# Will this change to a Trainium2 kernel pass its check?

The kernel runs 3 model parts in a row (ast, owsm, falcon3) on the 8 cores of one Trainium2 chip. It is written with Tile and Bass and kept as a source tree under src/, which a build step joins into one file. The check builds it, runs it in the instruction-level simulator with the race detector on, and compares the outputs with a reference. The source before the change passes.

## The change

~~~diff
--- a/src/ast/layer.py
+++ b/src/ast/layer.py
@@ -37,7 +37,7 @@
     p.gather[l].share_keys(made_k)
     p.gather[l].share_values(project.values(k, p, l, h))
     k.sp.wait(p.gather[l].got_v.line.now())
-def run(k, prepare_next):
+def run(k, prepare_next, early):
     p, banks = k.ast, k.banks
     k.nc.scalar.preload_act_table_set(EXP)
     k.warm(8)
@@ -55,7 +55,7 @@
         k.warm(10)
         tail = block(k, p, l, made_q, prepare_next if l == 0 else lambda k: None)
         if l + 1 == LAYERS:
-            return finish(k, p, l, *tail)
+            return finish(k, p, l, *tail, early)
         made_q = following(k, p, l, *tail)
 def block(k, p, l, made_q, prepare):
     ticks = attention(k, p, l, made_q)
@@ -107,10 +107,14 @@
     share(k, p, l + 1, h, made_k)
     made_q.append(project.queries(k, p, l + 1, B, h[B]))
     return made_q
-def finish(k, p, l, down_a, hid_b):
+def finish(k, p, l, down_a, hid_b, early):
     x = [mlp.close(k, p, A, down_a, f"b_down{l}", k.owsm.own(A))]
-    down = down_project(k, p, l, B, hid_b, None)
+    ahead = early(k, x[A])
+    advance(ahead)
+    down = down_project(k, p, l, B, hid_b, lambda: advance(ahead, 2))
     k.stream.pump()
-    k.warm(4)
+    advance(ahead)
+    k.warm(3)
+    drive(ahead)
     return x + [mlp.close(k, p, B, down, f"b_down{l}", k.owsm.own(B))]
 
--- a/src/owsm/config.py
+++ b/src/owsm/config.py
@@ -5,10 +5,11 @@
 HEADS, PAIRS, HIDDEN = 8, 4, 8
 SCALE = 0.125
 EXP, GELU, SILU = "natural_log_exp_and_others", "gelu_apprx_tanh_and_others", "silu_and_others"
-A, B, L = 0, 1, 2
-PIECES = (slice(3, 83), slice(83, 166), slice(0, 3))
-Q_COLS = (slice(3, 83), slice(83, 164), slice(2, 3))
-Q_PIECES = (slice(1, 81), slice(81, 162), slice(0, 1))
+A, B, H = 0, 1, 2
+COLS = (slice(3, 83), slice(83, 163))
+EDGE_COLS = (slice(0, 3), slice(163, 166))
+EDGE_QUERIES = slice(2, 4)
+Q_PIECES = (slice(1, 81), slice(81, 161), slice(0, 162, 161))
 QUERIES = (slice(0, 82), slice(82, 162))
 HALVES = (slice(0, 80), slice(80, 160))
 PAD, ROW = 8, 1296
--- a/src/owsm/enter.py
+++ b/src/owsm/enter.py
@@ -1,18 +1,21 @@
 from src.common import handout
 from src.owsm.config import A, B, HALO, TOKENS
-EDGES = ((slice(HALO, 2 * HALO), -1, slice(HALO + TOKENS, 2 * HALO + TOKENS)), (slice(TOKENS, TOKENS + HALO), 1, slice(0, HALO)))
+EDGES = ((slice(HALO, 2 * HALO), -1, slice(HALO, 2 * HALO)), (slice(TOKENS, TOKENS + HALO), 1, slice(0, HALO)))
 def share_edge(k, p, half, marks):
     gp, line, (cols, step, _) = k.nc.gpsimd, p.landing[half].line, EDGES[half]
     k.pool.wait(*marks)
     edge, dst = p.edges[half], p.landing[half].what
     k.pool.wait(k.pool.did(gp.tensor_copy(edge[:].rearrange("p c t -> p t c"), p.x[:, 0:6, cols])))
     k.exchange.send(lambda rank: [(rank % 4 ^ (rank + step) % 4, dst[:], edge[:], 0x1010, line)], {line: 2})
-def take_edge(k, p, half):
-    gp, box, cols = k.nc.gpsimd, p.landing[half], EDGES[half][2]
-    k.pool.wait(box.line.now())
-    src = box.what[:].rearrange("p c t -> p t c")
-    k.pool.did(gp.tensor_copy(p.x[:, 0:6, cols], src))
-    return k.pool.did(gp.tensor_copy(p.x[:, 6:8, cols], src[:, 0:2, :]))
+def take_edges(k, p):
+    gp = k.nc.gpsimd
+    for half in (A, B):
+        box, cols = p.landing[half], EDGES[half][2]
+        k.pool.wait(box.line.now())
+        src = box.what[:].rearrange("p c t -> p t c")
+        k.pool.did(gp.tensor_copy(p.xh[:, 0:6, cols], src))
+        mark = k.pool.did(gp.tensor_copy(p.xh[:, 6:8, cols], src[:, 0:2, :]))
+    return mark
 def repeat(k, p, half, marks):
     cols = slice(HALO + 80 * half, HALO + 80 * half + 80)
     k.dve.wait(*marks)
--- a/src/owsm/layer.py
+++ b/src/owsm/layer.py
@@ -2,7 +2,7 @@
 from src.common.kit import ACT
 from src.common.order import Ring, advance, drive
 from src.owsm import attend, combine, enter, loads, local
-from src.owsm.config import A, B, EPS, EXP, GELU, HALVES, HALO, HEADS, L, PIECES, Q_COLS, Q_PIECES, SCALE, SIDE, SILU, TOKENS, TURN
+from src.owsm.config import A, B, COLS, EDGE_QUERIES, EPS, EXP, GELU, H, HALVES, HALO, HEADS, Q_PIECES, SCALE, SIDE, SILU, TOKENS, TURN
 from src.owsm.plan import Plan, mask_table
 def begin(k, at):
     p = k.owsm = Plan(k, at)
@@ -16,41 +16,47 @@
     p.merge_conv.build(lambda j, c: p.vectors.col(f"merge{j}{c // 4}", c % 4), p.vectors.ready)
 class Normed:
     def __init__(self, k, p, piece, x_marks, bank):
-        self.marks, cols, vec = [], PIECES[piece], p.vectors
-        affines = [(p.ha.what[:, :, cols], p.ha, vec, "g_a", "b_a"), (p.hg.what[:, :, cols], p.hg, vec, "g_g", "b_g")]
-        self.steps = p.norms[piece % 2].steps(p.x[:, :, cols], x_marks, EPS, bank, affines, self.marks)
+        self.marks, vec = [], p.vectors
+        view = lambda whole, edges: edges[:] if piece == H else whole[:, :, COLS[piece]]
+        affines = [(view(p.ha.what, p.hah), p.ha, vec, "g_a", "b_a"), (view(p.hg.what, p.hgh), p.hg, vec, "g_g", "b_g")]
+        self.steps = p.norms[piece % 2].steps(view(p.x, p.xh), x_marks, EPS, bank, affines, self.marks)
     def end(self):
         drive(self.steps)
         return [[[m] for m in marks] for marks in self.marks]
+def keys(k, p, piece, h, bank):
+    mine = p.gather.my_k.claim(k.act)[:, :, HALVES[piece]]
+    part = (p.ha.what[:, :, COLS[piece]], h[0], mine)
+    return heads.features(k, k.stream["ow_w_k"], (p.vectors, "b_k"), [part], Ring([bank]), heads.copy(k), piece == B)[0]
+def early(k, x_marks):
+    p, banks = k.owsm, k.banks
+    enter.share_edge(k, p, A, x_marks)
+    p.h = [Normed(k, p, A, [enter.repeat(k, p, A, x_marks)], banks[7])]
+    for _ in range(3):
+        advance(p.h[A].steps)
+        yield
+    p.h[A] = p.h[A].end()
+    yield
+    p.made_k = keys(k, p, A, p.h[A], banks[4])
 def front(k, p, x_marks, wide):
-    vec, g, ha = p.vectors, p.gather, p.ha.what
+    vec, g, ha, h = p.vectors, p.gather, p.ha.what, p.h
     k.hand_over()
-    for half in (A, B):
-        enter.share_edge(k, p, half, x_marks[half])
-    ready = [enter.repeat(k, p, half, x_marks[half]) for half in (A, B)]
-    n = [Normed(k, p, A, [ready[A]], wide.next())]
-    advance(n[A].steps, 2)
-    n.append(Normed(k, p, B, [ready[B], enter.take_edge(k, p, A)], wide.next()))
-    advance(n[B].steps)
+    enter.share_edge(k, p, B, x_marks[B])
+    n = Normed(k, p, B, [enter.repeat(k, p, B, x_marks[B])], wide.next())
+    advance(n.steps)
     g.ones()
+    h.append(n.end())
     p.attention.q_scale = SCALE
     p.attention.blank()
-    h = [n[A].end()]
-    mine = g.my_k.claim(k.act)
-    keys = lambda piece, cols, last: heads.features(k, k.stream["ow_w_k"], (vec, "b_k"), [(ha[:, :, cols], h[piece][0], mine[:, :, HALVES[piece]])], wide, heads.copy(k), last)[0]
-    made_k = keys(A, slice(3, 83), False)
-    h.append(n[B].end())
-    g.share_keys(made_k + keys(B, slice(83, 163), True))
+    g.share_keys(p.made_k + keys(k, p, B, h[B], wide.next()))
     every = [m for piece in h for tile in piece[0] for m in tile]
     g.share_values(heads.values(k, k.stream["ow_w_v"], p.bv, ha[:, :, HALO : HALO + TOKENS], every, g, HEADS, wide, [k.stream["ow_bv"].landed]))
-    n.append(Normed(k, p, L, [enter.take_edge(k, p, B)], wide.next()))
-    h.append(n[L].end())
+    h.append(Normed(k, p, H, [enter.take_edges(k, p)], wide.next()).end())
     k.nc.scalar.preload_act_table_set(GELU)
-    u, squared = zip(*[local.normed_part(k, p, piece, h[piece][1], wide) for piece in (A, B, L)])
-    gate = [local.gate_part(k, p, piece, h[piece][1], wide, piece == L) for piece in (A, B, L)]
+    u, squared = zip(*[local.normed_part(k, p, piece, h[piece][1], wide) for piece in (A, B, H)])
+    gate = [local.gate_part(k, p, piece, h[piece][1], wide, piece == H) for piece in (A, B, H)]
     k.nc.scalar.preload_act_table_set(EXP)
     shared = local.share_sums(k, p, u, squared)
-    parts = [(ha[:, :, Q_COLS[piece]], h[piece][0], Q_PIECES[piece]) for piece in (A, B, L)]
+    parts = [(ha[:, :, COLS[i]], h[i][0], Q_PIECES[i]) for i in (A, B)] + [(p.hah[:, :, EDGE_QUERIES], h[H][0], Q_PIECES[H])]
     made_q = sum(heads.features(k, k.stream["ow_w_q"], (vec, "b_q"), parts, wide, heads.place(k, p.attention)), ())
     p.ha.used(k.pe.now())
     k.sp.wait(g.got_v.line.now())
@@ -127,7 +133,7 @@
     return [close(A), close(B)]
 def run(k, x_marks):
     p, banks = k.owsm, k.banks
-    u, gate, shared, made_q = front(k, p, x_marks, Ring(banks[0:6] + banks[7:8]))
+    u, gate, shared, made_q = front(k, p, x_marks, Ring(banks[1:6] + banks[7:8] + banks[0:1]))
     pair = middle(k, p, u, gate, shared, made_q)
     return back(k, p, pair, Ring(banks[2:8] + banks[0:2]))
 
--- a/src/owsm/local.py
+++ b/src/owsm/local.py
@@ -3,15 +3,26 @@
 from src.common.exchange import PARTNER
 from src.common.kit import ACT, ALU
 from src.owsm import combine
-from src.owsm.config import A, B, EPS, OWN, PIECES, Q_COLS, Q_PIECES, QUERIES, SIDE, SUMS, W
+from src.owsm.config import A, B, COLS, EDGE_COLS, EDGE_QUERIES, EPS, H, OWN, Q_PIECES, QUERIES, SIDE, SUMS, W
 def normed_part(k, p, piece, h, banks):
-    cols = PIECES[piece]
-    done, _ = mlp.hidden(k, k.stream["ow_w_in"], p.hg.what[:, :, cols], h, p.u[:, :, cols], banks, OWN, ACT.Gelu_apprx_tanh, (p.vectors, "b_in1"), first=4)
-    k.pool.wait(*done[0])
-    return done[0], [k.pool.did(k.nc.gpsimd.tensor_tensor(p.usq[:, :, cols], p.u[:, :, cols], p.u[:, :, cols], ALU.mult))]
+    block = k.stream["ow_w_in"]
+    if piece == H:
+        bank = banks.next()
+        ps = mlp.view(bank, k, OWN, 6)
+        p.vectors.add(ps, "b_in1", 0, OWN, True)
+        k.act.wait(k.pe.did(mlp.accumulate(k, ps, block.tile, p.hgh, h, first=4, start=False)))
+        done = [k.act.did(k.nc.scalar.activation(p.u[:, :, c], ps[:, :, 3 * i : 3 * i + 3], ACT.Gelu_apprx_tanh)) for i, c in enumerate(EDGE_COLS)]
+        bank.used(*done)
+        cols = EDGE_COLS
+    else:
+        cols = [COLS[piece]]
+        done = mlp.hidden(k, block, p.hg.what[:, :, cols[0]], h, p.u[:, :, cols[0]], banks, OWN, ACT.Gelu_apprx_tanh, (p.vectors, "b_in1"), first=4)[0][0]
+    k.pool.wait(*done)
+    return done, [k.pool.did(k.nc.gpsimd.tensor_tensor(p.usq[:, :, c], p.u[:, :, c], p.u[:, :, c], ALU.mult)) for c in cols]
 def gate_part(k, p, piece, h, banks, last):
     block = k.stream["ow_w_in"]
-    done, made = mlp.hidden(k, block, p.hg.what[:, :, Q_COLS[piece]], h, p.gate[:, :, Q_PIECES[piece]], banks, OWN, ACT.Gelu_apprx_tanh, (p.vectors, "b_in0"))
+    x = p.hgh[:, :, EDGE_QUERIES] if piece == H else p.hg.what[:, :, COLS[piece]]
+    done, made = mlp.hidden(k, block, x, h, p.gate[:, :, Q_PIECES[piece]], banks, OWN, ACT.Gelu_apprx_tanh, (p.vectors, "b_in0"))
     if last:
         block.released = made
         p.hg.used(made)
@@ -19,7 +30,7 @@
 def share_sums(k, p, u, squared):
     bank = k.banks[SUMS]
     ps = bank.claim(k.pe)[:, 0 : 2 * W]
-    parts = [(ps[:, lo + c.start : lo + c.stop], src[:, :, c], marks[i]) for lo, src, marks in ((0, p.u, u), (W, p.usq, squared)) for i, c in enumerate(PIECES)]
+    parts = [(ps[:, lo + c.start : lo + c.stop], src[:, :, c], marks[i]) for lo, src, marks in ((0, p.u, u), (W, p.usq, squared)) for c, i in ((COLS[A], A), (COLS[B], B), (EDGE_COLS[0], H), (EDGE_COLS[1], H))]
     k.dve.wait(norms.sums(k, parts))
     copied = k.dve.did(k.nc.vector.tensor_copy(p.my_sums[0:1, :], ps[0:1, :]))
     k.pool.wait(copied)
@@ -43,7 +54,7 @@
     for i in range(OWN):
         done = k.dve.did(nc.vector.tensor_scalar(p.ub[:, i, :], p.z16[:, i, :], p.vectors.col("g_s", i), p.vectors.col("b_s", i), ALU.mult, ALU.add))
     k.dve.wait(done, k.stream["ow_mask"].landed)
-    for edge in (slice(0, 3), slice(163, 166)):
+    for edge in EDGE_COLS:
         p.normed = k.dve.did(nc.vector.tensor_tensor(p.ub[:, :, edge], p.ub[:, :, edge], p.mask[:, edge].unsqueeze(1).to_broadcast([P, OWN, 3]), ALU.mult))
     yield
     gated, sent = [], []
--- a/src/owsm/plan.py
+++ b/src/owsm/plan.py
@@ -21,26 +21,28 @@
         self.landing = [Mailbox(k, f"ow_halo{h}", remote.take(f"ow_halo{h}", [P, HALO, 6])) for h in range(2)]
         self.their_sums = Mailbox(k, "ow_stat", remote.take("ow_stat", [P, 2 * W], F32))
         a = k.local("owsm")
-        self.edges = [a.take(f"ow_edge{h}", [P, HALO, 6]) for h in range(2)]
-        self.ha, self.hg = Slot(a.take("ow_ha", [P, D, W])), Slot(a.take("ow_hg", [P, D, W]))
+        self.xh, self.hah, self.hgh = (a.take(f"ow_{n}", [P, D, 6]) for n in ("xh", "hah", "hgh"))
         self.mix, self.mix_slot = a.take("ow_mix", [P, PAIRS, Q]), [Slot(None), Slot(None)]
-        self.gather = k.gather[0].open("ow", a, HEADS)
         self.u, self.usq = a.take("ow_u", [P, OWN, W]), a.take("ow_usq", [P, OWN, W])
         self.gate, self.gated = a.take("ow_gate", [P, OWN, Q]), a.take("ow_gated", [P, OWN, Q])
         self.my_sums = a.take("ow_mysum", [P, 2 * W], F32)
         self.sc, self.t = a.take("ow_sc", [P, 4, W], F32), a.take("ow_t", [P, OWN, W], F32)
-        self.z16 = a.take("ow_z16", [P, OWN, W])
-        self.ub = a.take("ow_ub", [P, OWN, W])
+        self.z16, self.ub = a.take("ow_z16", [P, OWN, W]), a.take("ow_ub", [P, OWN, W])
         self.pair = a.take("ow_pair", [P, 2 * OWN, Q])
+        self.halves = PairSum(k, a, remote, "ow_half", 2, [OWN, 82])
+        self.sums = PairSum(k, a, remote, "ow_sum", 4, [4, 80])
+        self.attention = Attention(k, a, "ow", HEADS, 82, Q)
+        late = Norm(k, a, "ow_norm1", D, 80)
+        a.top = max(a.top, k.arena.regions["ast"].top)
+        self.norms = [Norm(k, a, "ow_norm0", D, 80), late]
+        self.ha, self.hg = Slot(a.take("ow_ha", [P, D, W])), Slot(a.take("ow_hg", [P, D, W]))
+        self.edges = [a.take(f"ow_edge{h}", [P, HALO, 6]) for h in range(2)]
+        self.gather = k.gather[0].open("ow", a, HEADS)
         over = lambda name, low, i: k.arena.over(name, low.what, [P, 4, P], skip=1024 * i)
         self.rest = {(h, first): over(f"ow_brest{h}{first}", (self.ha, self.hg)[h], i) for h in range(2) for i, first in enumerate((0, 4))}
         self.z = k.arena.over("ow_z", self.hg.what, [P, 2 * OWN, TOKENS])
         self.x2 = k.arena.over("ow_x2", self.sc, [P, D, TOKENS], F32)
         self.hid = Slot(k.arena.over("ow_hid", self.u, [P, HIDDEN, TOKENS]))
-        self.norms = [Norm(k, a, f"ow_norm{h}", D, 84) for h in range(2)]
-        self.halves = PairSum(k, a, remote, "ow_half", 2, [OWN, 82])
-        self.sums = PairSum(k, a, remote, "ow_sum", 4, [4, 80])
-        self.attention = Attention(k, a, "ow", HEADS, 82, Q)
     def own(self, half):
         return self.x[:, 0:6, HALO + 80 * half : HALO + 80 * half + 80]
 def mask_table():
--- a/src/schedule.py
+++ b/src/schedule.py
@@ -29,7 +29,7 @@
         k.stream.pump()
         for loads in (first[4:], k.owsm.small, k.falcon3.small, second, k.owsm.order, falcon3.weights(k)):
             k.stream.append(loads)
-        x = ast.run(k, owsm.prepare)
+        x = ast.run(k, owsm.prepare, owsm.early)
         falcon3.prepare(k)
         y1 = owsm.run(k, x)
         falcon3.start(k, y1)
~~~

## Review

The change moves the first half of the owsm entry into the tail of the ast layer and reorders the memory plan. What does src/owsm/plan.py place, and in which order, before the change?

~~~text
$ cat -n src/owsm/plan.py | sed -n '1,60p'
1	import numpy as np
2	from src.common.arena import F32, P
3	from src.common.attention import Attention
4	from src.common.depthwise import Depthwise
5	from src.common.exchange import Mailbox
6	from src.common.norms import Norm
7	from src.common.order import Slot
8	from src.common.pairsum import PairSum
9	from src.common.vectors import Vectors
10	from src.owsm import loads
11	from src.owsm.config import D, HALO, HEADS, HIDDEN, OWN, PAIRS, Q, TOKENS, W
12	class Plan:
13	    def __init__(self, k, at):
14	        self.k = k
15	        fixed, remote = k.fixed, k.remote
16	        self.x = fixed.take("ow_x", [P, D, W])
17	        self.mask = fixed.take("ow_mask", [P, W], F32)
18	        self.bv = fixed.take("ow_bv", [P, HEADS * 64])
19	        self.conv, self.merge_conv = Depthwise(k, fixed, "ow_conv", 5, OWN), Depthwise(k, fixed, "ow_mconv", 3, 2 * OWN)
20	        self.vectors, self.late = (Vectors(k, fixed, f"ow{i}", v) for i, v in enumerate(loads.vectors(k, at)))
21	        self.landing = [Mailbox(k, f"ow_halo{h}", remote.take(f"ow_halo{h}", [P, HALO, 6])) for h in range(2)]
22	        self.their_sums = Mailbox(k, "ow_stat", remote.take("ow_stat", [P, 2 * W], F32))
23	        a = k.local("owsm")
24	        self.edges = [a.take(f"ow_edge{h}", [P, HALO, 6]) for h in range(2)]
25	        self.ha, self.hg = Slot(a.take("ow_ha", [P, D, W])), Slot(a.take("ow_hg", [P, D, W]))
26	        self.mix, self.mix_slot = a.take("ow_mix", [P, PAIRS, Q]), [Slot(None), Slot(None)]
27	        self.gather = k.gather[0].open("ow", a, HEADS)
28	        self.u, self.usq = a.take("ow_u", [P, OWN, W]), a.take("ow_usq", [P, OWN, W])
29	        self.gate, self.gated = a.take("ow_gate", [P, OWN, Q]), a.take("ow_gated", [P, OWN, Q])
30	        self.my_sums = a.take("ow_mysum", [P, 2 * W], F32)
31	        self.sc, self.t = a.take("ow_sc", [P, 4, W], F32), a.take("ow_t", [P, OWN, W], F32)
32	        self.z16 = a.take("ow_z16", [P, OWN, W])
33	        self.ub = a.take("ow_ub", [P, OWN, W])
34	        self.pair = a.take("ow_pair", [P, 2 * OWN, Q])
35	        over = lambda name, low, i: k.arena.over(name, low.what, [P, 4, P], skip=1024 * i)
36	        self.rest = {(h, first): over(f"ow_brest{h}{first}", (self.ha, self.hg)[h], i) for h in range(2) for i, first in enumerate((0, 4))}
37	        self.z = k.arena.over("ow_z", self.hg.what, [P, 2 * OWN, TOKENS])
38	        self.x2 = k.arena.over("ow_x2", self.sc, [P, D, TOKENS], F32)
39	        self.hid = Slot(k.arena.over("ow_hid", self.u, [P, HIDDEN, TOKENS]))
40	        self.norms = [Norm(k, a, f"ow_norm{h}", D, 84) for h in range(2)]
41	        self.halves = PairSum(k, a, remote, "ow_half", 2, [OWN, 82])
42	        self.sums = PairSum(k, a, remote, "ow_sum", 4, [4, 80])
43	        self.attention = Attention(k, a, "ow", HEADS, 82, Q)
44	    def own(self, half):
45	        return self.x[:, 0:6, HALO + 80 * half : HALO + 80 * half + 80]
46	def mask_table():
47	    token = TOKENS * np.arange(4)[:, None] - HALO + np.arange(W)[None, :]
48	    return ((token >= 0) & (token < 4 * TOKENS)).astype(np.float32)
~~~

The read showed the plan before the change: edges, ha and hg open the local owsm region, the norms come late in it. How are regions placed over each other, and what does a write to a.top do?

~~~text
$ cat -n src/common/arena.py | sed -n '1,80p'
1	from math import prod
2	from concourse import mybir
3	BF16, F32 = mybir.dt.bfloat16, mybir.dt.float32
4	P = 128
5	BANK = 512
6	class Region:
7	    def __init__(self, arena, start, size):
8	        self.arena, self.start, self.size, self.top = arena, start, size, 0
9	    def skip(self, size):
10	        at, self.top = self.start + self.top, self.top + -(-size // 32) * 32
11	        assert self.top <= self.size, (self.top, self.size)
12	        return at
13	    def take(self, name, shape, dtype=BF16):
14	        return self.arena.at(name, self.skip(prod(shape[1:]) * mybir.dt.size(dtype)), shape, dtype)
15	class Arena:
16	    def __init__(self, nc, total):
17	        self.nc, self.total = nc, total
18	        self.base = -(-nc.sbuf_base // 32) * 32
19	        self.slab = nc.alloc_sbuf_tensor("slab", [P, total // 4 + 8], F32)
20	        self.banks = [nc.alloc_psum_tensor(f"bank{i}", [P, BANK], F32) for i in range(8)]
21	        self.regions, self.offsets = {}, {}
22	    def at(self, name, offset, shape, dtype=BF16):
23	        assert offset + prod(shape[1:]) * mybir.dt.size(dtype) <= self.total, (name, offset, shape)
24	        tensor = self.nc.alloc_sbuf_tensor_at(name, list(shape), dtype, offset=self.base + offset)
25	        self.offsets[tensor.name] = offset
26	        return tensor
27	    def over(self, name, low, shape, dtype=BF16, skip=0):
28	        return self.at(name, self.offsets[low.name] + skip, shape, dtype)
29	    def region(self, name, start, size):
30	        assert start + size <= self.total
31	        self.regions[name] = Region(self, start, size)
32	        return self.regions[name]
~~~

In which order are the layers' memory plans and preparations made in src/schedule.py?

~~~text
$ cat -n src/schedule.py | sed -n '1,60p'
1	from concourse import mybir
2	from src.ast import layer as ast
3	from src.common.arena import P
4	from src.common.exchange import ARMS
5	from src.common.gather import Gather
6	from src.common.handout import Outputs
7	from src.common.kit import Kit
8	from src.falcon3 import layer as falcon3
9	from src.owsm import layer as owsm
10	from src.owsm.where import Where
11	RING, REMOTE, LOCAL, TOTAL = 91_744, 36_096, 57_728, 212_800
12	def run(tc, ins, outs):
13	    k = Kit(tc, ins, outs, TOTAL)
14	    nc = k.nc
15	    at = Where(nc)
16	    k.plan(RING, REMOTE, LOCAL)
17	    k.gather = [Gather(k, "even", 8), Gather(k, "odd", 6)]
18	    k.y1 = k.fixed.take("y1", [P, 8, 160])
19	    k.rows = Outputs(k, k.fixed, [o.shape for o in outs])
20	    k.exchange.enter()
21	    with tc.tile_critical(name="encoder"):
22	        k.constants()
23	        k.exchange.rouse(k.ones[:, 0:16], k.echo[:], k.ready)
24	        ast.begin(k)
25	        owsm.begin(k, at)
26	        falcon3.begin(k)
27	        first, second = ast.weights(k)
28	        k.stream.append(first[:4])
29	        k.stream.pump()
30	        for loads in (first[4:], k.owsm.small, k.falcon3.small, second, k.owsm.order, falcon3.weights(k)):
31	            k.stream.append(loads)
32	        x = ast.run(k, owsm.prepare)
33	        falcon3.prepare(k)
34	        y1 = owsm.run(k, x)
35	        falcon3.start(k, y1)
36	    with tc.tile_critical(name="falcon3", sync_engine=mybir.EngineType.Activation):
37	        falcon3.run(k)
38	        k.exchange.drain()
39	        k.pool.wait(k.exchange.roused.now())
40	        k.rows.arrived(k.sp, 0, 1)
41	        k.rows.arrived(k.pool, 2)
42	    tc.no_sync_barrier()
43	    for out, rows in zip(outs, k.rows.rows):
44	        nc.sync.dma_start(out[:, :], rows.landing[:, :], cond=at.first)
~~~

The plan alone does not show what the ast layer still uses at its tail. Which tiles, banks and engines does src/ast/layer.py use?

~~~text
$ cat -n src/ast/layer.py | sed -n '1,80p'
1	from src.ast import mlp, project
2	from src.ast.config import BANKS, EPS, EXP, HALVES, HEADS, HIDDEN, LAYERS, SCALE
3	from src.ast.enter import enter
4	from src.ast.plan import Plan, first_loads, loads
5	from src.common.order import Ring, advance, drive
6	A, B = 0, 1
7	def begin(k):
8	    p = k.ast = Plan(k)
9	    first, beside = first_loads(k, p)
10	    k.stream.beside(k.act, beside)
11	    k.stream.append(first)
12	    for gather in p.gather:
13	        gather.ones()
14	    p.attention.q_scale = 1.0
15	    p.attention.blank()
16	    return p
17	def weights(k):
18	    return [loads(k, k.ast, l) for l in range(LAYERS)]
19	class Normed:
20	    def __init__(self, k, p, half, x_marks, stage, l):
21	        self.marks, cols = [], HALVES[half]
22	        gain, bias = ("g_a", "b_a") if stage == "norm1" else ("g_m", "b_m")
23	        affine = (p.h.what[:, :, cols], p.h, p.vectors, f"{gain}{l}", f"{bias}{l}")
24	        self.steps = p.norms[half].steps(p.x[:, :, cols], x_marks, EPS, k.banks[BANKS[stage][half]], [affine], self.marks)
25	    def more(self, n=1):
26	        advance(self.steps, n)
27	    def end(self):
28	        drive(self.steps)
29	        return [[m] for m in self.marks[0]]
30	def attention(k, p, l, made_q):
31	    a, g, banks = p.attention, p.gather[l], k.banks
32	    a.open(kt=g.kt, v=g.v, mix=p.mix, mix_slot=p.mix_slot, banks=Ring(banks[0:4]), flips=banks[4], pvs=banks[5], general=Ring(banks[7:8]), queries=HALVES,
33	           k_marks=[[g.got_k.line.now(), *m] for m in made_q], v_marks=[g.got_v.line.now()], scale=SCALE, bias=None, group=HEADS)
34	    a.spare_keys(g.got_k.line.now())
35	    return a.steps([(half, head) for half in range(2) for head in range(HEADS)])
36	def share(k, p, l, h, made_k):
37	    p.gather[l].share_keys(made_k)
38	    p.gather[l].share_values(project.values(k, p, l, h))
39	    k.sp.wait(p.gather[l].got_v.line.now())
40	def run(k, prepare_next):
41	    p, banks = k.ast, k.banks
42	    k.nc.scalar.preload_act_table_set(EXP)
43	    k.warm(8)
44	    x = enter(k, p, Ring(banks[6:8]))
45	    p.vectors.turn(banks[4], *(k.stream[f"ast_rows{i}"].landed for i in range(2)))
46	    n = [Normed(k, p, half, x[half], "norm1", 0) for half in range(2)]
47	    drive(n[A].steps, n[B].steps)
48	    h = [one.end() for one in n]
49	    k.warm(5)
50	    made_k = [project.keys(k, p, 0, half, h[half]) for half in range(2)]
51	    share(k, p, 0, h, made_k[A] + made_k[B])
52	    made_q = [project.queries(k, p, 0, half, h[half]) for half in range(2)]
53	    for l in range(LAYERS):
54	        k.stream.pump()
55	        k.warm(10)
56	        tail = block(k, p, l, made_q, prepare_next if l == 0 else lambda k: None)
57	        if l + 1 == LAYERS:
58	            return finish(k, p, l, *tail)
59	        made_q = following(k, p, l, *tail)
60	def block(k, p, l, made_q, prepare):
61	    ticks = attention(k, p, l, made_q)
62	    advance(ticks, 12)
63	    o = [mlp.project(k, p, "o", l, A, p.mix[:, :, HALVES[A]], [p.attention.mixed[A]] * 3)]
64	    drive(ticks)
65	    p.attention.qt.used(k.pe.now())
66	    x = [mlp.close(k, p, A, o[A], f"b_o{l}")]
67	    n = [Normed(k, p, A, x[A], "norm2", l)]
68	    n[A].more()
69	    o.append(mlp.project(k, p, "o", l, B, p.mix[:, :, HALVES[B]], [p.attention.mixed[B]] * 3))
70	    for half in range(2):
71	        p.mix_slot[half].used(o[half][4])
72	    k.stream.pump()
73	    n[A].more()
74	    k.warm(7)
75	    h = [n[A].end()]
76	    hid = [mlp.up(k, p, l, A, h[A])]
77	    prepare(k)
78	    x.append(mlp.close(k, p, B, o[B], f"b_o{l}"))
79	    n.append(Normed(k, p, B, x[B], "norm2", l))
80	    n[B].more()
~~~

schedule.py showed LOCAL 57728, REMOTE 36096 and RING 91744. Where does the kit put fixed, remote, ring and local regions, and what does hand_over make engines wait for?

~~~text
$ cat -n src/common/kit.py | sed -n '1,80p'
1	from concourse import mybir
2	from src.common.arena import BF16, F32, P, Arena
3	from src.common.exchange import Exchange
4	from src.common.order import Bank, Lines
5	from src.common.stream import Stream
6	ACT = mybir.ActivationFunctionType
7	ALU = mybir.AluOpType
8	AX = mybir.AxisListType
9	class Kit:
10	    def __init__(self, tc, ins, outs, total):
11	        self.tc, self.nc, self.ins, self.outs = tc, tc.nc, ins, outs
12	        self.arena = Arena(tc.nc, total)
13	        self.exchange = Exchange(self)
14	        self.lines = Lines(tc)
15	        self.pe, self.act, self.dve, self.pool, self.sp = (getattr(self.lines, n) for n in ("pe", "act", "dve", "pool", "sp"))
16	        self.banks = [Bank(b) for b in self.arena.banks]
17	        self.spare = []
18	    def plan(self, ring, remote, local):
19	        a = self.arena
20	        self.stream = Stream(self, 0, ring)
21	        self.remote = a.region("remote", ring, remote)
22	        self.local = lambda name: a.region(name, ring + remote, local)
23	        self.fixed = a.region("fixed", ring + remote + local, a.total - ring - remote - local)
24	    def warm(self, n, bank=None):
25	        bank = bank or self.banks[5]
26	        out = bank.claim(self.pe)[:]
27	        self.pe.wait(self.ready)
28	        for _ in range(n):
29	            last = self.nc.tensor.matmul(out, lhsT=self.ones[:], rhs=self.ones[:, 0:1].to_broadcast([P, 512]), start=True, stop=True)
30	        bank.used(self.pe.did(last))
31	    def chores(self, n):
32	        for _ in range(min(n, len(self.spare))):
33	            self.spare.pop(0)()
34	    def hand_over(self):
35	        lines = (self.pe, self.act, self.dve, self.pool)
36	        for line in lines:
37	            line.wait(*(other.now() for other in lines))
38	        self.exchange.drain()
39	        left = self.pool.did(self.nc.gpsimd.memset(self.tick[:], 0.0))
40	        for line in lines:
41	            line.wait(left)
42	    def constants(self):
43	        nc, a, pool = self.nc, self.fixed, self.pool
44	        self.zero, self.tick, self.echo = (a.take(n, [P, 16]) for n in ("zero", "tick", "echo"))
45	        pool.did(nc.gpsimd.memset(self.zero[:], 0.0))
46	        self.ones, self.ident, self.anti = a.take("ones", [P, P]), a.take("ident", [P, P]), a.take("anti", [P, P])
47	        ones = pool.did(nc.gpsimd.memset(self.ones[:], 1.0))
48	        self.ones_row = a.take("ones_row", [1, P], F32)
49	        pool.did(nc.gpsimd.memset(self.ones_row[:], 1.0))
50	        self.eps = {}
51	        for eps in (1e-5, 1e-6):
52	            self.eps[eps] = a.take(f"eps{len(self.eps)}", [P, 1], F32)
53	            pool.did(nc.gpsimd.memset(self.eps[eps][:], eps))
54	        pool.wait(ones)
55	        pool.did(nc.gpsimd.affine_select(self.ident[:], self.ones[:], pattern=[[1, P]], compare_op=ALU.is_equal, fill=0.0, base=0, channel_multiplier=-1))
56	        self.ready = pool.did(nc.gpsimd.affine_select(self.anti[:], self.ones[:], pattern=[[1, P]], compare_op=ALU.is_equal, fill=0.0, base=-81, channel_multiplier=1))
~~~

The ast layer imports its Plan from src.ast.plan. Which tiles lie in the ast region, and in which order and size?

~~~text
$ cat -n src/ast/plan.py | sed -n '1,60p'
1	from src.ast.config import D, HALF, HEADS, HIDDEN, LAYERS, TILES_QK, TOKENS
2	from src.common.arena import F32, P
3	from src.common.attention import Attention
4	from src.common.norms import Norm
5	from src.common.order import Slot
6	from src.common.pairsum import PairSum
7	from src.common.vectors import Vectors
8	VECTORS = (("g_a", 6), ("b_a", 6), ("b_q", 3), ("b_k", 3), ("b_o", 6), ("g_m", 6), ("b_m", 6), ("b_up", 12), ("b_down", 6))
9	class Plan:
10	    def __init__(self, k):
11	        a, remote = k.local("ast"), k.remote
12	        self.x0 = a.take("ast_x0", [P, 2, 768])
13	        self.x = a.take("ast_x", [P, D, TOKENS], F32)
14	        self.bv = a.take("ast_bv", [P, LAYERS, HEADS * 64])
15	        self.h = Slot(a.take("ast_h", [P, D, TOKENS]))
16	        self.mix = a.take("ast_mix", [P, TILES_QK, TOKENS])
17	        self.mix_slot = [Slot(None), Slot(None)]
18	        self.hid = [Slot(a.take(f"ast_hid{h}", [P, HIDDEN, HALF])) for h in range(2)]
19	        self.gather = [k.gather[l].open(f"ast{l}", a, HEADS) for l in range(LAYERS)]
20	        self.norms = [Norm(k, a, f"ast_norm{h}", D, HALF) for h in range(2)]
21	        self.sums = PairSum(k, a, remote, "ast", 2, [D, HALF])
22	        self.attention = Attention(k, a, "ast", HEADS, HALF, TOKENS)
23	        self.vectors = Vectors(k, k.fixed, "ast", [([f"{n}{l}" for l in range(LAYERS)], k.ins[f"ast_{n}"][:, :].flatten(), c) for n, c in VECTORS])
24	def first_loads(k, p):
25	    x = k.ins["ast_x"][:, :].rearrange("(h p) d -> p h d", h=2)
26	    early, late = p.vectors.pieces[:6], p.vectors.pieces[6:]
27	    return [("ast_x0", p.x0, [((slice(0, HALF),), x)]), ("ast_rows1", p.vectors.rows, late)], [("ast_rows0", p.vectors.rows, early)]
28	def loads(k, p, l):
29	    def w(name, tiles, cols):
30	        return f"ast_w_{name}{l}", [P, tiles, cols], [((slice(None),), k.ins[f"ast_w_{name}"][l, :, :].rearrange("(t p) c -> p t c", p=P))]
31	    bias = [("ast_bv", p.bv, [((slice(None),), k.ins["ast_b_v"][:, :].unsqueeze(0).to_broadcast([P, LAYERS, HEADS * 64]))])]
32	    return [w("k", D, 384), *(bias if l == 0 else []), w("v", D, 384), w("q", D, 384), w("o", 3, 768), w("up", D, 1536), w("down", HIDDEN, 768)]
~~~

The owsm plan builds two Norm tiles and the change shrinks them to 80 columns. What does Norm place and in which steps, engines and banks does it run?

~~~text
$ cat -n src/common/norms.py | sed -n '1,80p'
1	from src.common.arena import BF16, F32, P
2	from src.common.kit import ACT, ALU
3	from src.common.order import Slot
4	SHARES, FEW = "dadpdadp", 8
5	class Norm:
6	    def __init__(self, k, a, name, tiles, cols):
7	        self.k, self.tiles, self.most = k, tiles, cols
8	        self.xb, self.sq = Slot(a.take(f"{name}_xb", [P, tiles, cols])), Slot(a.take(f"{name}_sq", [P, tiles, cols]))
9	        self.t, self.sc = Slot(a.take(f"{name}_t", [P, tiles, cols], F32)), Slot(a.take(f"{name}_sc", [P, 4, cols], F32))
10	    def steps(self, x, ready, eps, bank, affines, marks):
11	        k, nc, tiles, n = self.k, self.k.nc, self.tiles, x.shape[2]
12	        sq, rounded = self.sq.claim(k.pool, k.dve)[:, :, 0:n], ready
13	        xb = x
14	        if x.dtype == F32:
15	            xb = self.xb.claim(k.act)[:, :, 0:n]
16	            k.act.wait(*ready)
17	            rounded = [k.act.did(nc.scalar.copy(xb, x))]
18	        squared, cut = [], tiles * 5 // 8
19	        for line, engine, part in ((k.dve, nc.vector, slice(0, cut)), (k.pool, nc.gpsimd, slice(cut, tiles))):
20	            line.wait(*rounded)
21	            squared.append(line.did(engine.tensor_tensor(sq[:, part, :], xb[:, part, :], xb[:, part, :], ALU.mult)))
22	        yield
23	        ps = bank.claim(k.pe)
24	        total, squares = ps[:, 0:n], ps[:, n : 2 * n]
25	        summed = sums(k, ((total, xb, rounded), (squares, sq, squared)))
26	        self.xb.used(summed)
27	        self.sq.used(summed)
28	        yield
29	        k.dve.wait(summed)
30	        sc = self.sc.claim(k.dve)
31	        mean, rstd, averaged, inverted = deviation(k, total, squares, tiles * P, eps, sc, n, bank)
32	        yield
33	        t = self.t.claim(k.dve)[:, :, 0:n]
34	        wide = [P, tiles, n]
35	        k.dve.wait(averaged, *ready)
36	        centered = k.dve.did(nc.vector.tensor_tensor(t, x, mean.unsqueeze(1).to_broadcast(wide), ALU.subtract))
37	        yield
38	        k.dve.wait(inverted, centered)
39	        z = self.xb.claim(k.dve)[:, :, 0:n]
40	        scaled = k.dve.did(nc.vector.tensor_tensor(z, t, rstd.unsqueeze(1).to_broadcast(wide), ALU.mult))
41	        self.sc.used(scaled)
42	        self.t.used(scaled)
43	        yield
44	        for out, slot, vectors, gain, bias in affines:
45	            marks.append(self.affine(out, slot, z, scaled, vectors, gain, bias))
46	            yield
47	    def affine(self, out, slot, z, scaled, vectors, gain, bias):
48	        k, nc, n = self.k, self.k.nc, self.tiles
49	        if z.shape[2] <= FEW:
50	            slot.claim(k.dve)
51	            k.dve.wait(scaled, vectors.ready)
52	            wide = lambda key: vectors.cols_of(key).unsqueeze(2).to_broadcast([P, n, z.shape[2]])
53	            k.dve.wait(k.dve.did(nc.vector.tensor_tensor(out, z, wide(gain), ALU.mult)))
54	            done = [k.dve.did(nc.vector.tensor_tensor(out, out, wide(bias), ALU.add))] * n
55	            self.xb.used(done[0])
56	            return done
57	        slot.claim(k.dve, k.act, k.pool)
58	        for line in (k.dve, k.act, k.pool):
59	            line.wait(scaled, vectors.ready)
60	        done = []
61	        for i in range(n):
62	            g, b, o, x = vectors.col(gain, i), vectors.col(bias, i), out[:, i, :], z[:, i, :]
63	            if SHARES[i % 8] == "a":
64	                done.append(k.act.did(nc.scalar.activation(o, x, ACT.Identity, scale=g, bias=b)))
65	            else:
66	                line, engine = (k.dve, nc.vector) if SHARES[i % 8] == "d" else (k.pool, nc.gpsimd)
67	                done.append(line.did(engine.tensor_scalar(o, x, g, b, ALU.mult, ALU.add)))
68	        self.xb.used(*done[-5:])
69	        return done
70	def sums(k, parts):
71	    k.pe.wait(k.ready)
72	    first = True
73	    for out, src, marks in parts:
74	        k.pe.wait(*marks)
75	        for t in range(src.shape[1]):
76	            last = k.nc.tensor.matmul(out, lhsT=k.ones[:], rhs=src[:, t, :], start=first, stop=(t == src.shape[1] - 1), skip_group_check=True)
77	            first = False
78	    return k.pe.did(last)
79	def deviation(k, total, squares, d, eps, sc, n, bank=None):
80	    nc = k.nc
~~~

Hazards: local bytes shared with the ast layer, size of the local region, banks 7 and 4 busy at the ast tail, my_k of the gather, the halo message sent before hand_over, the xh edge semantics. What does the gather hold?

~~~text
$ cat -n src/common/gather.py | sed -n '1,80p'
1	from src.common.arena import BF16, P
2	from src.common.attention import HEAD, WIDE
3	from src.common.exchange import Mailbox
4	from src.common.order import Slot
5	PEERS = ((1, 0x1111), (2, 0x2222), (3, 0x4444), (0, 0x8888))
6	TOKENS = 160
7	class Gather:
8	    def __init__(self, k, name, heads):
9	        self.k, self.name = k, name
10	        self.k_at, self.v_at = k.remote.skip(4 * heads // 2 * TOKENS * 2), k.remote.skip(5 * heads * WIDE * 2)
11	        self.got_k, self.got_v = Mailbox(k, f"{name}_k", None), Mailbox(k, f"{name}_v", None)
12	        self.sent_k, self.sent_v = k.exchange.line(f"{name}_sent_k"), k.exchange.line(f"{name}_sent_v")
13	    def open(self, name, a, heads):
14	        return Share(self, name, a, heads)
15	class Share:
16	    def __init__(self, gather, name, a, heads):
17	        self.k, self.gather, at = gather.k, gather, gather.k.arena.at
18	        self.got_k, self.got_v = gather.got_k, gather.got_v
19	        self.kt = at(f"{name}_kt", gather.k_at, [P, 4, heads // 2, TOKENS], BF16)
20	        self.v = at(f"{name}_v", gather.v_at, [P, 5, heads, WIDE], BF16)
21	        self.my_k = Slot(a.take(f"{name}_myk", [P, heads // 2, TOKENS]))
22	        self.my_v = Slot(a.take(f"{name}_myv", [P, 2, heads, WIDE]))
23	    def ones(self):
24	        k, v = self.k, self.my_v.what
25	        k.pool.did(k.nc.gpsimd.memset(v[:, 0, :, :], 1.0))
26	        self.filled = k.pool.did(k.nc.gpsimd.memset(v[0:32, 1, :, :], 1.0))
27	    def share_keys(self, marks):
28	        k, line, kt, mine = self.k, self.got_k.line, self.kt, self.my_k.what
29	        k.pool.wait(*marks)
30	        moves = lambda rank: [(j, kt[:, rank % 4, :, :], mine[:], mask, line) for j, mask in PEERS]
31	        self.my_k.used(k.exchange.send(moves, {line: 16}, self.gather.sent_k))
32	    def share_values(self, marks):
33	        k, line, v, mine = self.k, self.got_v.line, self.v, self.my_v.what
34	        k.pool.wait(*marks)
35	        def moves(rank):
36	            g = rank % 4
37	            for j, mask in PEERS:
38	                yield j, v[:, g, :, :], mine[:, 0, :, :], mask, line
39	                yield j, v[32 * g : 32 * g + 32, 4, :, :], mine[0:32, 1, :, :], mask, line
40	        self.my_v.used(k.exchange.send(moves, {line: 32}, self.gather.sent_v))
~~~

The read of the ast layer named BANKS without its values. Which banks and dimensions does the config file of ast give?

~~~text
$ grep -rnE = src/ast/config.py
1:LAYERS, EPS = 2, 1e-5
2:D, TOKENS, HALF = 6, 160, 80
3:HEADS, TILES_QK, HIDDEN = 6, 3, 12
4:SCALE = 0.125
5:EXP, GELU = "natural_log_exp_and_others", "gelu_apprx_tanh_and_others"
6:BANKS = {"norm1": (7, 3), "k": (4, 5), "v": (1, 2), "q": (6, 7), "o": (6, 0), "norm2": (6, 3), "up": ((1, 2), (1, 2)), "down": (6, 0)}
7:HALVES = (slice(0, 80), slice(80, 160))
~~~

Which values do D, OWN, HALO, W, Q, SUMS and TURN have in the owsm config?

~~~text
$ grep -rnE = src/owsm/config.py
1:EPS = 1e-5
2:D, TOKENS, HALO = 8, 160, 3
3:W, Q = TOKENS + 2 * HALO, TOKENS + 2
4:OWN = 4
5:HEADS, PAIRS, HIDDEN = 8, 4, 8
6:SCALE = 0.125
7:EXP, GELU, SILU = "natural_log_exp_and_others", "gelu_apprx_tanh_and_others", "silu_and_others"
8:A, B, L = 0, 1, 2
9:PIECES = (slice(3, 83), slice(83, 166), slice(0, 3))
10:Q_COLS = (slice(3, 83), slice(83, 164), slice(2, 3))
11:Q_PIECES = (slice(1, 81), slice(81, 162), slice(0, 1))
12:QUERIES = (slice(0, 82), slice(82, 162))
13:HALVES = (slice(0, 80), slice(80, 160))
14:PAD, ROW = 8, 1296
15:SUMS, SIDE, TURN = 6, 6, 7
~~~

The plan takes PairSum tiles from local and remote memory. Which sizes does PairSum take, and in which way does it send, count and receive?

~~~text
$ cat -n src/common/pairsum.py | sed -n '1,60p'
1	from src.common.arena import P
2	from src.common.exchange import ACROSS, Mailbox, PARTNER
3	from src.common.order import Slot
4	class PairSum:
5	    def __init__(self, k, local, remote, name, channels, shape):
6	        self.k, self.turn, (self.tiles, self.most) = k, [0] * channels, shape
7	        both = [[f"{name}{c}{i}" for i in range(2)] for c in range(channels)]
8	        self.mine = [[Slot(local.take(f"{n}_mine", [P, self.tiles * self.most])) for n in row] for row in both]
9	        self.sent = [[k.exchange.line(f"{n}_sent") for n in row] for row in both]
10	        self.theirs = [[Mailbox(k, n, remote.take(f"{n}_theirs", [P, self.tiles * self.most])) for n in row] for row in both]
11	    def send(self, channel, partial, marks, n=None):
12	        k, turn = self.k, self.turn[channel] % 2
13	        self.turn[channel] += 1
14	        slot, box = self.mine[channel][turn], self.theirs[channel][turn]
15	        size = self.tiles * (n or self.most)
16	        mine, theirs = slot.claim(k.act)[:, 0:size], box.what[:, 0:size]
17	        k.act.wait(*marks)
18	        copied = k.act.did(k.nc.scalar.copy(mine.rearrange("p (t c) -> p t c", t=self.tiles), partial))
19	        k.pool.wait(copied)
20	        slot.used(k.exchange.send(lambda rank: [(PARTNER, theirs, mine, ACROSS, box.line)], {box.line: 8}, self.sent[channel][turn]))
21	        return box, copied
22	    def add(self, box, out, n=None):
23	        self.k.pe.wait(box.line.now())
24	        theirs = box.what[:, 0 : self.tiles * (n or self.most)].rearrange("p (t c) -> p t c", t=self.tiles)
25	        return self.k.nc.tensor.matmul(out, lhsT=self.k.ident[:], rhs=theirs, start=False, stop=True, skip_group_check=True)
~~~

Both plans take an Attention. Which tiles does Attention place, and what does blank write?

~~~text
$ cat -n src/common/attention.py | sed -n '1,50p'
1	from src.common.arena import BF16, F32, P
2	from src.common.kit import ACT, ALU, AX
3	from src.common.order import Ring, Slot
4	TILES, HEAD, WIDE = 5, 64, 66
5	class Attention:
6	    def __init__(self, k, a, name, heads, nq, queries):
7	        self.k, self.heads = k, heads
8	        self.top = Ring([Slot(a.take(f"{name}_top{i}", [P, nq])) for i in range(2)])
9	        self.neg = Ring([Slot(a.take(f"{name}_neg{i}", [P, 1], F32)) for i in range(2)])
10	        self.diag = Ring([Slot(a.take(f"{name}_diag{i}", [P, nq])) for i in range(2)])
11	        self.qt = Slot(a.take(f"{name}_qt", [P, heads, queries]))
12	        self.prob = Ring([Slot(a.take(f"{name}_prob{i}", [P, TILES, nq])) for i in range(3)])
13	        self.rest = Slot(a.take(f"{name}_rest", [P, heads // 2, P]))
14	        self.over = Ring([Slot(a.take(f"{name}_over{i}", [P, heads], F32)) for i in range(2)])
15	        self.rows = Ring([Slot(a.take(f"{name}_rows{i}", [P, heads * HEAD])) for i in range(2)])
16	    def blank(self):
17	        k, pool = self.k, self.k.pool
18	        self.blanked = [pool.did(k.nc.gpsimd.memset(s.what[:], 0.0)) for s in (self.qt, *self.diag.slots)]
19	    def place(self, out, cols):
20	        k, qt = self.k, self.qt.claim(self.k.act, self.k.dve)
21	        k.act.wait(*self.blanked)
22	        k.dve.wait(*self.blanked)
23	        even = k.act.did(k.nc.scalar.activation(qt[0:64, 0 : self.heads : 2, cols], out[0:64], ACT.Copy, scale=self.q_scale))
24	        odd = k.dve.did(k.nc.vector.tensor_scalar(qt[64:128, 1 : self.heads : 2, cols], out[64:128], self.q_scale, None, ALU.mult))
25	        return even, odd
26	    def open(self, **given):
27	        self.__dict__.update(given)
28	        self.mixed, self.later = [[], []], []
29	    def spare_keys(self, *marks):
30	        k = self.k
31	        rest = self.rest.claim(k.pool)
32	        k.pool.wait(*marks)
33	        src = self.kt[:, :, :, P:160].rearrange("p s h c -> p h s c")
34	        self.rest_mark = k.pool.did(k.nc.gpsimd.tensor_copy(rest[:].rearrange("p h (s c) -> p h s c", s=4), src))
35	    def scores(self, u):
36	        k, head, half = self.k, u.head, u.half
37	        cols = self.queries[half]
38	        nq = u.nq = cols.stop - cols.start
39	        hp = head // 2
40	        u.bank = self.banks.next()
41	        u.st = u.bank.claim(k.pe)[:, 0 : TILES * nq].rearrange("p (t q) -> p t q", t=TILES)
42	        k.pe.wait(*self.k_marks[half])
43	        for t in range(TILES):
44	            if t == 4:
45	                k.pe.wait(self.rest_mark)
46	            keys = self.kt[:, t, hp, 0:P] if t < 4 else self.rest.what[:, hp, :]
47	            last = k.nc.tensor.matmul(u.st[:, t, :], lhsT=keys, rhs=self.qt.what[:, head, cols], start=(t == 0), stop=False, skip_group_check=True)
48	        last, spent = self.bias(u) if self.bias else (last, None)
49	        scored = k.pe.did(last)
50	        if spent:
~~~

The sizes printed so far: owsm tiles up to the late norm end at 42112 bytes and the ast tiles at 41760, so norm0, ha, hg, edges and my_k lie above the ast layer. The waits of the combine step and of Depthwise were not read and stay open with low weight. Does the changed kernel pass the check?

## Verdict

1. The change runs the halo send, norm and keys of half A in the ast tail, before hand_over, which ordered them after all ast work. The halo columns move to xh, hah and hgh.
2. Memory: the owsm tiles through the late norm sum to 42112 bytes, the ast tiles to 41760. norm0, ha, hg, edges, my_k and my_v start at 42112 and touch no ast tile; with 6400 + 5312 + 128 + 3392 the top is 57344, below 57728. xh, hah, hgh and norm1 are written after hand_over.
3. Banks: early uses 7 for the norm and 4 for the keys; down B holds 0, warm 5.
4. Order: Pool and DVE wait for the mark of close A before edge copy and repeat. The edge copy is waited for before the send.
5. Values: xh holds columns 0 to 2 and 163 to 165; EDGE_QUERIES gives 2 and 163, placed at queries 0 and 161.
6. The heaviest risk, bytes shared with live ast tiles, is closed by step 2. Unread, among others: combine and Depthwise, likely unaffected.

Forecast: passes.

## The check

~~~text
tile_stack_ast_owsm_falcon3.py: 39 modules, 1634 lines
Relative error of output 0 in the simulator: 4.000e-03
Relative error of output 1 in the simulator: 5.006e-03
Relative error of output 2 in the simulator: 5.740e-03
1 passed
~~~

## What the pass rests on

The check passed with relative errors 4.000e-03, 5.006e-03 and 5.740e-03. The weightiest choice is the place of the early tiles above the ast tiles. What does the check report when norm0 alone lies low, at 288, where the printed sizes put its t at 2848 to 5408 and ast_x at 3072 to 6912?

The plan takes the tiles of the early half only once the local region has reached 42112 bytes, above the ast tiles, which end at 41760. This keeps norm0 off ast_x. With norm0 taken right after hgh, at 288, its t lies at 2848 to 5408 and its sc at 5408 to 6688, over ast_x. DVE writes t during the ast tail, before the DVE addition in close for half B reads ast_x. The accesses are ordered, so no race is due; the read should find bytes last written through ow_norm0_t.

~~~diff
--- a/src/owsm/plan.py
+++ b/src/owsm/plan.py
@@ -22,6 +22,7 @@
         self.their_sums = Mailbox(k, "ow_stat", remote.take("ow_stat", [P, 2 * W], F32))
         a = k.local("owsm")
         self.xh, self.hah, self.hgh = (a.take(f"ow_{n}", [P, D, 6]) for n in ("xh", "hah", "hgh"))
+        soon = Norm(k, a, "ow_norm0", D, 80)
         self.mix, self.mix_slot = a.take("ow_mix", [P, PAIRS, Q]), [Slot(None), Slot(None)]
         self.u, self.usq = a.take("ow_u", [P, OWN, W]), a.take("ow_usq", [P, OWN, W])
         self.gate, self.gated = a.take("ow_gate", [P, OWN, Q]), a.take("ow_gated", [P, OWN, Q])
@@ -34,7 +35,7 @@
         self.attention = Attention(k, a, "ow", HEADS, 82, Q)
         late = Norm(k, a, "ow_norm1", D, 80)
         a.top = max(a.top, k.arena.regions["ast"].top)
-        self.norms = [Norm(k, a, "ow_norm0", D, 80), late]
+        self.norms = [soon, late]
         self.ha, self.hg = Slot(a.take("ow_ha", [P, D, W])), Slot(a.take("ow_hg", [P, D, W]))
         self.edges = [a.take(f"ow_edge{h}", [P, HALO, 6]) for h in range(2)]
         self.gather = k.gather[0].open("ow", a, HEADS)
~~~

The likely outcome is a bad read: the build should pass, then the simulator should stop at the vector addition of close in src/ast/mlp.py, line 28, because ast_x bytes of half B would be last written through ow_norm0_t or ow_norm0_sc.

~~~text
tile_stack_ast_owsm_falcon3.py: 39 modules, 1635 lines
E   concourse.bass_interp.WorkerFailure: Worker process crashed during simulation: 4 (exit code 1)
E   Worker 4 raised RuntimeError: Attempt to read data for sbuf tensor timed_kernel/ast_x_638 (id: 20) accessed memory that's potentially conflicting with
E     - timed_kernel/ow_norm0_t_715 (debug: Some(OpDebugInfo(OpDebugInfoData { op_name: None, tensorizer_id: None, filename: Some("tile_stack_ast_owsm_falcon3.py"), lineno: Some(27), bass_funcname: Some("common_arena__Arena.at"), kernel_name: Some("test_tile_stack_ast_owsm_falcon3:timed_kernel"), 
E     - timed_kernel/ow_norm0_sc_716 (debug: Some(OpDebugInfo(OpDebugInfoData { op_name: None, tensorizer_id: None, filename: Some("tile_stack_ast_owsm_falcon3.py"), lineno: Some(27), bass_funcname: Some("common_arena__Arena.at"), kernel_name: Some("test_tile_stack_ast_owsm_falcon3:timed_kernel"), 
E    [len(self.mem_ids) = 199]
E   caused by RuntimeError: in instruction I-15028: OpDebugInfo(OpDebugInfoData { op_name: None, tensorizer_id: None, filename: Some("tile_stack_ast_owsm_falcon3.py"), lineno: Some(755), bass_funcname: Some("ast_mlp__close"), kernel_name: Some("test_tile_stack_ast_owsm_falcon3:timed_kernel"), 
1 failed
~~~

## Why

In src/owsm/plan.py the changed order takes norm0, ha, hg, edges and my_k after the late norm, from 42112 bytes on, while the ast tiles end at 41760. The early half therefore writes in these tiles before hand_over without touching ast_x, which close in src/ast/mlp.py still reads for half B. The try that moved norm0 alone to 288 bears this out for norm0: the read of ast_x in close met bytes of ow_norm0_t and ow_norm0_sc. The runs do not isolate the place of ha, hg, edges and my_k, the early halo send, banks 7 and 4, or the edge tiles. In these runs, norm0 held when written over no live ast tile, by place or after hand_over, and failed when written over ast_x before its last read.

Read before the verdict: src/owsm/plan.py:1-60, src/common/arena.py:1-80, src/schedule.py:1-60, src/ast/layer.py:1-80, src/common/kit.py:1-80, src/ast/plan.py:1-60, src/common/norms.py:1-80, src/common/gather.py:1-80, src/common/pairsum.py:1-60, src/common/attention.py:1-50.
